# Will this change to a Trainium2 kernel pass its check?

The kernel runs 3 model parts in a row (whispd, granmoe, helium) on the 8 cores of one Trainium2 chip. It is written with Tile and Bass and kept as a source tree under src/, which a build step joins into one file. The check builds it, runs it in the instruction-level simulator with the race detector on, and compares the outputs with a reference. The source before the change passes.

## The change

~~~diff
--- a/src/schedule.py
+++ b/src/schedule.py
@@ -56,7 +56,9 @@
     cross_kv.values_copied(k, 0)
     qkv.queries(k, index)
     qkv.keys(k, index)
+    biases.values(k)
     qkv.values(k, index)
+    warm.spin(k, 4, bank=0)
     self_attn.scores(k)
     self_attn.maxima(k)
     cross_kv.turned(k, 1, index)
@@ -64,7 +66,7 @@
     consts.below_keys(k, 0, 4)
     warm.spin(k, 6, bank=0)
     self_attn.rows(k)
-    biases.values(k)
+    biases.values_kept(k)
     self_attn.shift(k)
     warm.spin(k, 5, bank=0)
     self_attn.mix(k)
--- a/src/whispd/biases.py
+++ b/src/whispd/biases.py
@@ -20,8 +20,9 @@
     for n, first in enumerate((B_CV, B_V)):
         last = row(k.pe, bank[:, 192 * n : 192 * n + 192], t.ones[0:1, 0:128], t.rows[0:1, first : first + 192], opens=n == 0)
     last.then_inc(k.sem("bias.pe"), 1)
+def values_kept(k):
     wait(k, k.dve, ("bias.pe", 2))
-    k.dve.tensor_copy(out=t.v_bias[:].rearrange("p n v -> p (n v)"), in_=bank[:, 0:384]).then_inc(k.sem("bias.dve"), 1)
+    k.dve.tensor_copy(out=k.t.v_bias[:].rearrange("p n v -> p (n v)"), in_=k.ps[1][:, 0:384]).then_inc(k.sem("bias.dve"), 1)
 def keys_out(k, out, bank, n, width, sem):
     t, dve = k.t, k.dve
     both = bank[0:E, 0 : 2 * width].rearrange("e (h r) -> e h r", h=2)
~~~

## Review

The change moves the bias matmuls of biases.values ahead of qkv.values and adds a warm.spin on bank 0, with the copy split into values_kept. What does src/schedule.py order around these lines?

~~~text
$ cat -n src/schedule.py | sed -n '1,80p'
1	from src import pace
2	from src.common import consts, exchange, stream, tables, vectors, warm
3	from src.common.order import wait
4	from src.granmoe import combine, experts, fold
5	from src.granmoe import loads as granmoe_loads
6	from src.granmoe import tokens as granmoe_tokens
7	from src.helium import attend, cache, output
8	from src.helium import loads as helium_loads
9	from src.helium import qkv as helium_qkv
10	from src.helium import tokens as helium_tokens
11	from src.whispd import biases, cross_attn, cross_kv, cross_q, handover, loads, mlp, norms, out_proj, qkv, self_attn
12	NORM = 32
13	def emit(k):
14	    every = loads.weights(k) + granmoe_loads.weights(k) + helium_loads.weights(k)
15	    pace.set(every)
16	    index = {load.name: i for i, load in enumerate(every)}
17	    enter(k, every)
18	    whispd(k, index)
19	    granmoe(k, index)
20	    helium(k, index)
21	    settle(k)
22	def enter(k, every):
23	    for name in ("gain", "keys"):
24	        vectors.fetch(k, k.act, name, loads.group(k, name))
25	    stream.issue(k, every)
26	    tables.logs(k)
27	    k.locate()
28	    wait(k, k.pe, ("consts.warm", 1))
29	    warm.spin(k, 32, bank=3, on=k.t.turn_all)
30	    vectors.fetch(k, k.pool, "values", loads.group(k, "values"))
31	    consts.emit(k)
32	    vectors.fetch(k, k.pool, "out", loads.below_x(k))
33	    exchange.meet(k)
34	    for name in ("cross", "mlp"):
35	        vectors.fetch(k, k.pool, name, loads.group(k, name))
36	def whispd(k, index):
37	    self_attention(k, index)
38	    cross_attention(k, index)
39	    feed_forward(k, index)
40	def self_attention(k, index):
41	    t = k.t
42	    wait(k, k.pe, ("consts.pool", 1), ("consts.dve", 2))
43	    norms.statistics(k, index)
44	    norms.normalize(k)
45	    cross_kv.turned(k, 0, index)
46	    cross_kv.lifted(k, 0)
47	    norms.first_gains(k)
48	    norms.turn_in(k)
49	    cross_kv.product_keys(k, 0, index)
50	    qkv.seed(k)
51	    biases.keys(k)
52	    consts.around_values(k)
53	    biases.keys_kept(k)
54	    cross_kv.keys_copied(k, 0)
55	    cross_kv.product_values(k, 0, index)
56	    cross_kv.values_copied(k, 0)
57	    qkv.queries(k, index)
58	    qkv.keys(k, index)
59	    qkv.values(k, index)
60	    self_attn.scores(k)
61	    self_attn.maxima(k)
62	    cross_kv.turned(k, 1, index)
63	    cross_kv.lifted(k, 1)
64	    consts.below_keys(k, 0, 4)
65	    warm.spin(k, 6, bank=0)
66	    self_attn.rows(k)
67	    biases.values(k)
68	    self_attn.shift(k)
69	    warm.spin(k, 5, bank=0)
70	    self_attn.mix(k)
71	    cross_kv.product_keys(k, 1, index)
72	    warm.spin(k, 8, bank=3)
73	    self_attn.turned(k)
74	    cross_kv.keys_copied(k, 1)
75	    out_proj.gather(k, "heads", t.mix_t, t.mix_all, ("self.dve", 7))
76	    source_tiles(k, index)
77	    out_proj.project(k, "heads", index, "wo", t.mix_all)
78	def source_tiles(k, index):
79	    for i in range(1, 6):
80	        if i < 5:
~~~

Lines 56 to 77 show that biases.values sits after self_attn.rows today and would move before qkv.values. What does src/whispd/biases.py write, wait on and increment in values and in keys?

~~~text
$ cat -n src/whispd/biases.py | sed -n '1,50p'
1	from src.common.kinds import ADD
2	from src.common.matmul import row
3	from src.common.order import wait
4	from src.whispd.config import B_CK, B_CV, B_K, B_V, E
5	def keys(k):
6	    t, bank = k.t, k.ps[5]
7	    for n, first in enumerate((B_CK, B_K)):
8	        for h in range(3):
9	            at, column = E if h == 1 else 0, 3 * n + h
10	            last = row(k.pe, bank[at : at + E, column : column + 1], t.rows[0:1, first + h * E : first + h * E + E], t.ones[0:1, 0:1], opens=column < 2)
11	    last.then_inc(k.sem("bias.pe"), 1)
12	def keys_kept(k):
13	    wait(k, k.dve, ("bias.pe", 1))
14	    by_head = k.ps[5][:, 0:6].rearrange("e (n h) -> e n h", n=2)
15	    for some, heads in ((slice(0, E), slice(0, 3, 2)), (slice(E, 2 * E), slice(1, 2))):
16	        k.dve.tensor_copy(out=k.t.k_bias[some, :, heads], in_=by_head[some, :, heads]).then_inc(k.sem("bias.dve"), 1)
17	def values(k):
18	    t, bank = k.t, k.ps[1]
19	    wait(k, k.pe, ("vec.values", 32))
20	    for n, first in enumerate((B_CV, B_V)):
21	        last = row(k.pe, bank[:, 192 * n : 192 * n + 192], t.ones[0:1, 0:128], t.rows[0:1, first : first + 192], opens=n == 0)
22	    last.then_inc(k.sem("bias.pe"), 1)
23	    wait(k, k.dve, ("bias.pe", 2))
24	    k.dve.tensor_copy(out=t.v_bias[:].rearrange("p n v -> p (n v)"), in_=bank[:, 0:384]).then_inc(k.sem("bias.dve"), 1)
25	def keys_out(k, out, bank, n, width, sem):
26	    t, dve = k.t, k.dve
27	    both = bank[0:E, 0 : 2 * width].rearrange("e (h r) -> e h r", h=2)
28	    wide = t.k_bias[0:E, n, 0:3:2].rearrange("e (h o) -> e h o", o=1).broadcast_to([E, 2, width])
29	    dve.tensor_tensor(out=out[:, 0:3:2, :], in0=both, in1=wide, op=ADD).then_inc(sem, 1)
30	    dve.tensor_scalar(out=out[:, 1, :], in0=bank[E : 2 * E, 0:width], scalar1=t.k_bias[E : 2 * E, n, 1:2], scalar2=None, op0=ADD).then_inc(sem, 1)
~~~

Lines 17 to 24 show the matmuls write k.ps[1] columns 0 to 383 after vec.values reaches 32, and a DVE copy reads them. The projections qkv.queries, qkv.keys and qkv.values lie around the moved matmuls; which banks do they write, and what do they wait on and increment?

~~~text
$ cat -n src/whispd/qkv.py | sed -n '1,70p'
1	from src.common.kinds import ds
2	from src.common.matmul import chain, row
3	from src.common.order import wait
4	from src.common.prenorm import ORDER, ready
5	from src.common.stream import need
6	from src.whispd import biases
7	from src.whispd.config import B_Q, E, ROWS
8	def pair_and_third(bank, n):
9	    return ((bank[:, 0:n], slice(0, 2 * E)), (bank[0:E, n : 2 * n], slice(2 * E, 3 * E)))
10	def seed(k):
11	    wait(k, k.pe, ("vec.keys", 48))
12	    for i, (out, cols) in enumerate(pair_and_third(k.ps[4], ROWS)):
13	        row(k.pe, out, k.t.rows[0:1, B_Q + cols.start : B_Q + cols.stop], k.t.ones[0:1, 0:ROWS], opens=i == 0)
14	def queries(k, index):
15	    t, act, bank = k.t, k.sem("qkv.act"), k.ps[4]
16	    need(k, k.pe, index, "wq.0")
17	    mine = ds(k.at.pe_rows, ROWS)
18	    for out, cols in pair_and_third(bank, ROWS):
19	        for c in ORDER:
20	            if cols.start == 0:
21	                ready(k, k.pe, "ln_a", c)
22	            last = chain(k.pe, out, [(t.wq[:, c, cols], t.h_t[:, c, mine])])
23	    last.then_inc(k.sem("qkv.pe"), 1)
24	    k.act.wait_ge(k.sem("qkv.pe"), 1)
25	    k.act.copy(out=t.queries[0:E, 0:3:2, :], in_=bank[0:E, 0 : 2 * ROWS].rearrange("e (h q) -> e h q", h=2)).then_inc(act, 1)
26	    k.act.copy(out=t.queries[0:E, 1, :], in_=bank[E : 2 * E, 0:ROWS]).then_inc(act, 1)
27	def keys(k, index):
28	    t, pe = k.t, k.pe
29	    need(k, pe, index, "wk.0")
30	    for i, (out, cols) in enumerate(pair_and_third(k.ps[2], 2 * ROWS)):
31	        last = chain(pe, out, [(t.wk[:, c, cols], t.h_t[:, c, :]) for c in range(6)], opens=i == 0)
32	    last.then_inc(k.sem("qkv.pe"), 1)
33	    wait(k, k.dve, ("qkv.pe", 2), ("bias.dve", 2))
34	    biases.keys_out(k, t.keys[0:E], k.ps[2], 1, 2 * ROWS, k.sem("qkv.dve"))
35	def values(k, index):
36	    t, pe, bank = k.t, k.pe, k.ps[3]
37	    need(k, pe, index, "wv.0")
38	    for j in range(2):
39	        last = chain(pe, bank[0:ROWS, j * 192 : j * 192 + 192], [(t.h_t[:, c, j * 96 : j * 96 + 96], t.wv[:, c, :]) for c in range(6)], opens=j == 0)
40	    last.then_inc(k.sem("qkv.pe"), 1)
41	    k.act.wait_ge(k.sem("qkv.pe"), 3)
42	    k.act.copy(out=t.values[:, :, :, 0:E], in_=bank[0:ROWS, 0:384].rearrange("r (j h e) -> r j h e", j=2, h=3)).then_inc(k.sem("qkv.act"), 1)
~~~

The scores, maxima and rows of self_attn come between the moved matmuls and the copy, shift and mix after the copy. Which banks do they write and read, and on which engines?

~~~text
$ cat -n src/whispd/self_attn.py | sed -n '1,80p'
1	from src.common import softmax
2	from src.common.kinds import ds
3	from src.common.matmul import chain
4	from src.common.order import wait
5	from src.common.transpose import turn
6	from src.whispd.config import E, HEADS, ROWS, SCALE, WIDE
7	SHIFTED = (4, 2)
8	def scores(k):
9	    t, ps, pe = k.t, k.ps, k.pe
10	    ident = t.ident[0:ROWS, 0:ROWS]
11	    wait(k, pe, ("consts.pool", 3), ("consts.dve", 3), ("qkv.act", 2), ("qkv.dve", 2))
12	    for bank, heads in ((4, (0, 1)), (2, (2,))):
13	        n = len(heads)
14	        wide = t.mask[:, ds(k.at.pe_mask, 192)].rearrange("q (o r) -> q o r", o=1).broadcast_to([ROWS, n, 192])
15	        chain(pe, ps[bank][0:ROWS, 0 : n * 192].rearrange("q (h r) -> q h r", h=n), [(ident, wide)], opens=True)
16	        for i, h in enumerate(heads):
17	            last = chain(pe, ps[bank][0:ROWS, i * 192 : i * 192 + 192], [(t.queries[:, h, :], t.keys[:, h, :])])
18	        last.then_inc(k.sem("self.pe"), 1)
19	def maxima(k):
20	    t, ps = k.t, k.ps
21	    done, dve = k.sem("self.pe"), k.sem("self.dve")
22	    k.dve.wait_ge(done, 1)
23	    softmax.negated_max(k.dve, t.neg[:, 0:2], ps[4][0:ROWS, 0:384].rearrange("q (h r) -> q h r", h=2)).then_inc(dve, 1)
24	    k.dve.wait_ge(done, 2)
25	    softmax.negated_max(k.dve, t.neg[:, 2:3], ps[2][0:ROWS, 0:192]).then_inc(dve, 1)
26	def rows(k):
27	    t, ps, pe = k.t, k.ps, k.pe
28	    done = k.sem("self.pe")
29	    wait(k, pe, ("self.dve", 2))
30	    for h in range(HEADS):
31	        last = softmax.max_row(pe, ps[5][E : E + 1, h * 96 : h * 96 + 96], t.neg[:, h : h + 1], t.ident)
32	    last.then_inc(done, 1)
33	    k.act.wait_ge(done, 3)
34	    k.act.copy(out=t.queries[E : E + 1], in_=ps[5][E : E + 1, 0:288].rearrange("e (h q) -> e h q", h=3)).then_inc(k.sem("self.act"), 1)
35	def shift(k):
36	    t, ps, pe = k.t, k.ps, k.pe
37	    done = k.sem("self.pe")
38	    strip = t.mask_t[:].rearrange("r j q -> r (j q)")
39	    for j, bank in enumerate(SHIFTED):
40	        hidden = strip[:, ds(k.at.pe_mask + 96 * j, 96)].rearrange("r (o q) -> r o q", o=1).broadcast_to([ROWS, HEADS, 96])
41	        chain(pe, ps[bank][0:ROWS, 0:288].rearrange("r (h q) -> r h q", h=3), [(t.ident[0:ROWS, 0:ROWS], hidden)], opens=True)
42	    wait(k, pe, ("self.act", 1))
43	    for j, bank in enumerate(SHIFTED):
44	        for h in range(HEADS):
45	            last = chain(pe, ps[bank][0:ROWS, h * 96 : h * 96 + 96], [(t.keys[:, h, j * 96 : j * 96 + 96], t.queries[:, h, :])])
46	        last.then_inc(done, 1)
47	        k.act.wait_ge(done, 4 + j)
48	        softmax.weights(k.act, t.probs[:, j, :], ps[bank][0:ROWS, 0:288], SCALE).then_inc(k.sem("self.act"), 1)
49	def mix(k):
50	    t, ps, pe = k.t, k.ps, k.pe
51	    done = k.sem("self.pe")
52	    wait(k, pe, ("qkv.act", 3))
53	    for j in range(2):
54	        wait(k, pe, ("self.act", 2 + j))
55	        for h in range(HEADS):
56	            last = chain(pe, ps[5][0:ROWS, h * WIDE : h * WIDE + WIDE], [(t.probs[:, j, h * 96 : h * 96 + 96], t.values[:, j, h, :])], opens=j == 0 and h == 0)
57	    last.then_inc(done, 1)
58	    wait(k, k.dve, ("self.pe", 6), ("bias.dve", 3))
59	    mixed = ps[5][0:ROWS, 0 : HEADS * WIDE].rearrange("q (h e) -> q h e", h=HEADS)
60	    softmax.divide(k.dve, t.mixed[:].rearrange("q (h e) -> q h e", h=HEADS), mixed, t.inverse[:], k.sem("self.dve"), 2, t.v_bias[0:ROWS, 1, :])
61	def turned(k):
62	    t, done = k.t, k.sem("self.pe")
63	    wait(k, k.pe, ("self.dve", 6))
64	    turn(k.pe, [(k.pb[4][0:32, j * 96 : j * 96 + 96], t.mixed[:, j:192:6]) for j in range(6)], t.ident).then_inc(done, 1)
65	    k.dve.wait_ge(done, 7)
66	    k.dve.tensor_copy(out=t.mix_t[:], in_=k.pb[4][0:32, 0:576]).then_inc(k.sem("self.dve"), 1)
~~~

self_attn.py shows banks 4, 2 and 5 in scores, maxima, rows, shift and mix, on PE, DVE and act; qkv.py shows banks 4, 2 and 3. Hazards opened: bank 1 or bank 0 shared with cross_kv or norms, DVE's wait bias.pe 1 overtaken by the second increment, PE blocked on vec.values. Which banks do KEYS, VALUES and turned use in cross_kv.py?

~~~text
$ cat -n src/whispd/cross_kv.py | sed -n '1,60p'
1	from src.common import exchange
2	from src.common.matmul import chain
3	from src.common.order import wait
4	from src.common.stream import need
5	from src.common.transpose import turn
6	from src.whispd import biases
7	from src.whispd.config import E, HEADS, WIDE
8	from src.whispd.qkv import pair_and_third
9	OWN = 6
10	PIECES = ((0, 2, 0), (2, 4, 1), (4, 5, 1), (5, 6, 1))
11	ARRIVED = [2 * exchange.ACROSS * sum(n == m for _, _, m in PIECES) for n in (0, 1)]
12	KEYS = (6, 0, 6, 5, 6, 5)
13	VALUES = (0, 2, 3, 2, 3, 2)
14	def values(t, i):
15	    return t.values_c[:, i, 0 : HEADS * WIDE].rearrange("p (h e) -> p h e", h=HEADS)
16	def turned(k, i, index):
17	    t = k.t
18	    need(k, k.pe, index, f"mem.{(0, 1, 1, 3, 3, 3)[i]}")
19	    wait(k, k.pe, ("kv.mem_t", i))
20	    turn(k.pe, [(k.pb[7][:, c * 128 : c * 128 + 128], t.mem[:, i, c:768:6]) for c in range(6)], t.ident).then_inc(k.sem("kv.turned"), 1)
21	def lifted(k, i):
22	    t = k.t
23	    wait(k, k.act, ("kv.turned", i + 1), ("kv.pv", max(i - 1, 0)))
24	    k.act.copy(out=t.mem_t[:, i % 2], in_=k.pb[7][:, 0:768].rearrange("p (c r) -> p c r", c=6)).then_inc(k.sem("kv.mem_t"), 1)
25	def product_keys(k, i, index):
26	    t, ps, mem_t = k.t, k.ps[KEYS[i]], k.t.mem_t[:, i % 2]
27	    if i == 0:
28	        need(k, k.pe, index, "wck.0")
29	    wait(k, k.pe, ("kv.keys", max(2 * i - 2, 0)), ("kv.mem_t", i + 1))
30	    for n, (out, cols) in enumerate(pair_and_third(ps, 128)):
31	        last = chain(k.pe, out, [(t.wck[:, c, cols], mem_t[:, c, :]) for c in range(6)], opens=n == 0)
32	    last.then_inc(k.sem("kv.pk"), 1)
33	def product_values(k, i, index):
34	    t, mem_t = k.t, k.t.mem_t[:, i % 2]
35	    if i == 0:
36	        need(k, k.pe, index, "wcv.0")
37	    wait(k, k.pe, ("kv.vals", max(i - 1, 0)), ("kv.mem_t", i + 1))
38	    chain(k.pe, k.ps[VALUES[i]][:, 0:192], [(mem_t[:, c, :], t.wcv[:, c, :]) for c in range(6)], opens=True).then_inc(k.sem("kv.pv"), 1)
39	def keys_copied(k, i):
40	    wait(k, k.dve, ("kv.pk", i + 1), ("bias.dve", 2))
41	    biases.keys_out(k, k.t.keys_c[0:E, i], k.ps[KEYS[i]], 0, 128, k.sem("kv.keys"))
42	def values_copied(k, i):
43	    wait(k, k.act, ("kv.pv", i + 1), *((("consts.dve", 3),) if i == 0 else ()))
44	    by_head = k.ps[VALUES[i]][:, 0:192].rearrange("r (h e) -> r h e", h=HEADS)
45	    k.act.copy(out=values(k.t, i)[:, :, 0:E], in_=by_head).then_inc(k.sem("kv.vals"), 1)
46	def piece(k, n):
47	    t, (lo, hi, count) = k.t, PIECES[n]
48	    wait(k, k.pool, ("kv.keys", 2 * hi), ("kv.vals", hi))
49	    flat = lambda ap: ap.rearrange("p i h e -> p (i h e)")
50	    exchange.across_halves(k, f"kv.in{count}", [
51	        (flat(t.keys_c[0:E, OWN + lo : OWN + hi]), flat(t.keys_c[0:E, lo:hi])),
52	        tuple(t.values_c[:, a + lo : a + hi].rearrange("p i w -> p (i w)") for a in (OWN, 0)),
53	    ])
~~~

Norms and transposes precede the moved matmuls; which banks does norms.py write and read?

~~~text
$ cat -n src/whispd/norms.py | sed -n '1,75p'
1	from src.common import prenorm
2	from src.common.order import wait
3	from src.common.stream import need
4	from src.whispd import config as c
5	from src.whispd.out_proj import residual
6	def _of(k, first):
7	    return k.t.gains[:, first : first + 6]
8	def _tiles(k):
9	    return [[(k.t.x[0:96, i, lo : lo + 384], lo, []) for lo in (0, 384)] for i in range(2)]
10	def statistics(k, index):
11	    need(k, k.dve, index, "x")
12	    prenorm.statistics(k, "ln_a", _tiles(k))
13	def normalize(k):
14	    prenorm.normalize(k, "ln_a", _tiles(k))
15	def first_gains(k):
16	    t = k.t
17	    k.dve.wait_ge(k.sem("vec.gain"), 32)
18	    k.dve.tensor_copy(out=t.gains[:, 0:12], in_=t.gains_in[:, 0:12]).then_inc(k.sem("gains.dve"), 1)
19	def turn_in(k):
20	    t = k.t
21	    k.dve.wait_ge(k.sem("gains.dve"), 1)
22	    k.act.wait_ge(k.sem("gains.dve"), 1)
23	    ready = [[("ln_a.dve", 8 + 2 * i), ("consts.pool", 1)] for i in range(2)]
24	    prenorm.transposed(k, "ln_a", 2, _of(k, c.GAIN_A), _of(k, c.BIAS_A), 2, t.h_t, ready)
25	def other_gains(k):
26	    wait(k, k.dve, ("vec.cross", 48), ("vec.mlp", 80))
27	    k.dve.tensor_copy(out=k.t.gains[:, 12:36], in_=k.t.gains_in[:, 12:36]).then_inc(k.sem("gains.dve"), 1)
28	    k.dve.wait_ge(k.sem("gains.dve"), 2)
29	    k.act.wait_ge(k.sem("gains.dve"), 2)
30	def before_cross(k):
31	    wait(k, k.pe, ("kv.vals", 6))
32	    prenorm.residual(k, "ln_c", residual(k, "heads"), _of(k, c.GAIN_C), _of(k, c.BIAS_C), 2, k.t.h_t[:, :, 0:96])
33	def before_mlp(k):
34	    prenorm.residual(k, "ln_m", residual(k, "heads2"), _of(k, c.GAIN_M), _of(k, c.BIAS_M), 2, k.t.h_t[:, :, 0:96])
~~~

cross_kv.py line 13 puts VALUES[0] in bank 0, written by product_values on PE and read by act at line 45, columns 0 to 191. The new warm.spin writes a range of bank 0 with its own operand. What does warm.py read by default, and does it wait or increment anything?

~~~text
$ cat -n src/common/warm.py | sed -n '1,20p'
1	def spin(k, count, bank=7, on=None):
2	    on = k.t.ident if on is None else on
3	    for _ in range(count):
4	        k.pe.matmul(k.ps[bank][:, 0:128], lhsT=on[:], rhs=on[:], start=True, stop=True, skip_group_check=True)
~~~

warm.py line 4 writes columns 0 to 127 and waits on nothing. Which banks and waits does prenorm.py use in transposed and ready?

~~~text
$ cat -n src/common/prenorm.py | sed -n '1,80p'
1	from src.common import warm
2	from src.common.kinds import ADD, FN, MUL, SUB
3	from src.common.order import wait
4	from src.common.transpose import turn
5	EPS = 1e-5
6	def statistics(k, name, tiles):
7	    t, d = k.t, k.sem(name + ".dve")
8	    for i, tile in enumerate(tiles):
9	        for j, (src, _, waits) in enumerate(tile):
10	            wait(k, k.dve, *waits)
11	            k.dve.bn_stats(out=t.ln_stats[:, i, j, :], in_=src).then_inc(d, 1)
12	        k.dve.wait_ge(d, 3 * i + 2)
13	        k.dve.bn_aggr(out=t.ln_mean[:, i, :], in_=t.ln_stats[:, i].rearrange("p a b -> p (a b)")).then_inc(d, 1)
14	        rstd(k, name, i)
15	def rstd(k, name, i):
16	    t, a = k.t, k.sem(name + ".act")
17	    wait(k, k.act, (name + ".dve", 3 * i + 3))
18	    k.act.activation(out=t.ln_rstd[:, i : i + 1], in_=t.ln_mean[:, i, 1:2], func=FN.Ln, bias=EPS).then_inc(a, 1)
19	    k.act.wait_ge(a, 2 * i + 1)
20	    k.act.activation(out=t.ln_rstd[:, i : i + 1], in_=t.ln_rstd[:, i : i + 1], func=FN.Exp, scale=-0.5).then_inc(a, 1)
21	def normalize(k, name, tiles):
22	    t, d = k.t, k.sem(name + ".dve")
23	    for i, tile in enumerate(tiles):
24	        k.dve.wait_ge(k.sem(name + ".act"), 2 * i + 2)
25	        for src, first, _ in tile:
26	            xn = t.xn[:, i, first : first + src.shape[-1]]
27	            k.dve.tensor_scalar(out=xn, in0=src, scalar1=t.ln_mean[:, i, 0:1], scalar2=t.ln_rstd[:, i : i + 1], op0=SUB, op1=MUL).then_inc(d, 1)
28	def normalize_banks(k, name, tile):
29	    t, d = k.t, k.sem(name + ".dve")
30	    (one, _, _), (two, first, _) = tile
31	    k.dve.wait_ge(k.sem(name + ".act"), 2)
32	    k.dve.scalar_tensor_tensor(out=t.ln_shift[:], in0=t.ln_mean[:, 0, 0:1], scalar=-1.0, in1=t.ln_rstd[:, 0:1], op0=MUL, op1=MUL).then_inc(d, 1)
33	    k.dve.tensor_scalar(out=t.xn[:, 0, 0:first], in0=one, scalar1=t.ln_mean[:, 0, 0:1], scalar2=t.ln_rstd[:, 0:1], op0=SUB, op1=MUL).then_inc(d, 1)
34	    wait(k, k.act, (name + ".dve", 4))
35	    k.act.activation(out=t.xn[:, 0, first:768], in_=two, func=FN.Identity, scale=t.ln_rstd[:, 0:1], bias=t.ln_shift[:, 0:1]).then_inc(k.sem(name + ".act"), 1)
36	def transposed(k, name, m, gain, bias, bank, out, ready_at):
37	    t, rows = k.t, 96 * m
38	    for i in range(m):
39	        if i:
40	            warm.spin(k, 3, bank=1)
41	        wait(k, k.pe, *ready_at[i])
42	        for part in (0, 1):
43	            dst = k.pb[bank + part]
44	            last = turn(k.pe, [(dst[:, c * rows + i * 96 : c * rows + i * 96 + 96], t.xn[:, i, 3 * part + c : 768 : 6]) for c in range(3)], t.ident)
45	            if i == m - 1:
46	                last.then_inc(k.sem(name + ".pe"), 1)
47	    k.dve.wait_ge(k.sem(name + ".pe"), 1)
48	    for c in range(3):
49	        src = k.pb[bank][:, c * rows : (c + 1) * rows]
50	        k.dve.tensor_scalar(out=out[:, c, :], in0=src, scalar1=gain[:, c : c + 1], scalar2=bias[:, c : c + 1], op0=MUL, op1=ADD).then_inc(k.sem(name + ".lo"), 1)
51	    k.act.wait_ge(k.sem(name + ".pe"), 2)
52	    for c in range(3, 6):
53	        src = k.pb[bank + 1][:, (c - 3) * rows : (c - 2) * rows]
54	        k.act.activation(out=out[:, c, :], in_=src, func=FN.Identity, scale=gain[:, c : c + 1], bias=bias[:, c : c + 1]).then_inc(k.sem(name + ".hi"), 1)
55	def residual(k, name, tile, gain, bias, bank, out):
56	    statistics(k, name, [tile])
57	    normalize_banks(k, name, tile)
58	    transposed(k, name, 1, gain, bias, bank, out, [[(name + ".dve", 5), (name + ".act", 3)]])
59	ORDER = (0, 3, 1, 4, 2, 5)
60	def ready(k, engine, name, c):
61	    engine.wait_ge(k.sem(name + (".lo" if c < 3 else ".hi")), c % 3 + 1)
~~~

The act read at cross_kv.py line 45 raises kv.vals. Which lines of src/ wait on kv.vals, and does one of them stand on PE before the new spin?

~~~text
$ grep -rnE 'kv\.vals|qkv\.act|consts\.dve|kv\.pv' src
src/pace.py:4:    ("wup.5", 8, (("kv.vals", 6),)),
src/schedule.py:42:    wait(k, k.pe, ("consts.pool", 1), ("consts.dve", 2))
src/common/consts.py:5:    t, dve, pool, d = k.t, k.dve, k.pool, k.sem("consts.dve")
src/common/consts.py:19:    wait(k, pool, ("consts.dve", 1))
src/common/consts.py:27:    k.dve.memset(k.t.values_c[:, 0:6, 64:208], 1.0).then_inc(k.sem("consts.dve"), 1)
src/common/consts.py:31:    t, dve, d = k.t, k.dve, k.sem("consts.dve")
src/common/consts.py:37:    wait(k, dve, ("consts.dve", 7))
src/common/consts.py:39:    wait(k, dve, ("consts.dve", 8))
src/whispd/cross_attn.py:44:    wait(k, k.pe, ("cross.exp", u - 1) if u >= 2 else ("kv.vals", 6))
src/whispd/cross_kv.py:23:    wait(k, k.act, ("kv.turned", i + 1), ("kv.pv", max(i - 1, 0)))
src/whispd/cross_kv.py:37:    wait(k, k.pe, ("kv.vals", max(i - 1, 0)), ("kv.mem_t", i + 1))
src/whispd/cross_kv.py:38:    chain(k.pe, k.ps[VALUES[i]][:, 0:192], [(mem_t[:, c, :], t.wcv[:, c, :]) for c in range(6)], opens=True).then_inc(k.sem("kv.pv"), 1)
src/whispd/cross_kv.py:43:    wait(k, k.act, ("kv.pv", i + 1), *((("consts.dve", 3),) if i == 0 else ()))
src/whispd/cross_kv.py:45:    k.act.copy(out=values(k.t, i)[:, :, 0:E], in_=by_head).then_inc(k.sem("kv.vals"), 1)
src/whispd/cross_kv.py:48:    wait(k, k.pool, ("kv.keys", 2 * hi), ("kv.vals", hi))
src/whispd/handover.py:26:    wait(k, k.pe, ("consts.dve", 7))
src/whispd/self_attn.py:11:    wait(k, pe, ("consts.pool", 3), ("consts.dve", 3), ("qkv.act", 2), ("qkv.dve", 2))
src/whispd/self_attn.py:52:    wait(k, pe, ("qkv.act", 3))
src/whispd/qkv.py:15:    t, act, bank = k.t, k.sem("qkv.act"), k.ps[4]
src/whispd/qkv.py:42:    k.act.copy(out=t.values[:, :, :, 0:E], in_=bank[0:ROWS, 0:384].rearrange("r (j h e) -> r j h e", j=2, h=3)).then_inc(k.sem("qkv.act"), 1)
src/whispd/norms.py:31:    wait(k, k.pe, ("kv.vals", 6))
src/granmoe/experts.py:45:    wait(k, k.pe, ("consts.dve", 9), ("hand.act", 1), ("hand.dve", 1))
~~~

No listed wait on kv.vals or qkv.act stands on PE between the first values product and the new spin: self_attn.py line 11 comes later and prenorm ready, as qkv.queries calls it, waits on ln_a.lo and ln_a.hi. The moved matmuls also lose consts.pool 3 and consts.dve 3 ahead of them. Which constants does consts.py write under those counts?

~~~text
$ cat -n src/common/consts.py | sed -n '1,45p'
1	from src.common.kinds import ADD, FREE, GE, NE
2	from src.common.order import wait
3	HIDDEN = -float(2**100)
4	def emit(k):
5	    t, dve, pool, d = k.t, k.dve, k.pool, k.sem("consts.dve")
6	    dve.memset(t.turn_all[:], 1.0).then_inc(k.sem("consts.warm"), 1)
7	    dve.memset(t.ident[:], 0.0)
8	    dve.memset(t.seat[0:96], 0.0)
9	    dve.memset(t.seat[96:97], 1.0)
10	    dve.memset(t.mask[:, 0:192], 0.0)
11	    dve.memset(t.mask[:, 192:288], HIDDEN)
12	    dve.memset(t.mask_t[:, 0:2, :], 0.0)
13	    dve.memset(t.mask_t[:, 2, :], HIDDEN).then_inc(d, 1)
14	    dve.memset(t.ones_col[:], 1.0)
15	    dve.memset(t.quarter[:], 0.25)
16	    for tensor, value in ((t.keys, 1.0), (t.queries, 0.0), (t.queries_c, 0.0)):
17	        dve.memset(tensor[64:128], value)
18	    dve.memset(t.ones[:], 1.0).then_inc(d, 1)
19	    wait(k, pool, ("consts.dve", 1))
20	    selects = ((t.ident[:], NE, 1, 128), (t.mask[:, 96:192], GE, 1, 96), (t.mask_t[:, 1, :], GE, -1, 96), (t.seat[0:96], NE, 1, 96))
21	    for step, (out, op, sign, n) in enumerate(selects):
22	        wait(k, pool, ("consts.pool", step))
23	        fill = 1.0 if op == NE else HIDDEN
24	        pool.affine_select(out=out, in_=out, compare_op=op, fill=fill, base=0, pattern=[[-sign, n]], channel_multiplier=sign).then_inc(k.sem("consts.pool"), 1)
25	def around_values(k):
26	    k.dve.memset(k.t.values[:, :, :, 64], 1.0)
27	    k.dve.memset(k.t.values_c[:, 0:6, 64:208], 1.0).then_inc(k.sem("consts.dve"), 1)
28	def below_keys(k, lo, hi):
29	    k.dve.memset(k.t.keys_c[64:128, lo:hi], 1.0).then_inc(k.sem("consts.below"), hi - lo)
30	def emit_folds(k):
31	    t, dve, d = k.t, k.dve, k.sem("consts.dve")
32	    with k.nc.allow_low_precision(reason="sums of one 1 and zeros"):
33	        for out, rows, n in ((t.fold24, 96, 24), (t.fold16, 128, 16), (t.fold3, 24, 3)):
34	            copies = t.ident[0:rows, 0:rows].rearrange("r (c i) -> r i c", i=n)
35	            dve.tensor_reduce(out=out[:], in_=copies, axis=FREE, op=ADD).then_inc(d, 1)
36	        dve.tensor_tensor(out=t.batch[:], in0=t.ident[0:64, 0:24], in1=t.ident[0:64, 32:56], op=ADD).then_inc(d, 1)
37	    wait(k, dve, ("consts.dve", 7))
38	    dve.memset(t.strip[:], 0.0).then_inc(d, 1)
39	    wait(k, dve, ("consts.dve", 8))
40	    dve.tensor_copy(out=t.strip[:, 168:192], in_=t.ident[0:24, 0:24]).then_inc(d, 1)
~~~

consts.py line 18 writes ones under consts.dve 2, which schedule.py line 42 awaits. The PE waits need wk.0 and wv.0 lie between the act copy and the spin. On which queue does stream.issue start them, and what does need wait on?

~~~text
$ cat -n src/common/stream.py | sed -n '1,45p'
1	RING = 8
2	class Load:
3	    def __init__(self, name, dst, src, after=(), ahead=RING):
4	        self.name, self.dst, self.src, self.after, self.ahead, self.even = name, dst, src, after, ahead, ahead
5	def slot(k, i):
6	    return k.sem(f"stream.{i % RING}")
7	def complete(k, engine, i):
8	    engine.wait_ge(slot(k, i), 16 * (i // RING + 1))
9	def issue(k, loads, first=0, end=None):
10	    for i, load in list(enumerate(loads))[first:end]:
11	        if load.even < load.ahead:
12	            before = i - load.even
13	            k.sp.wait_op(slot(k, before), _even_only(k, 16 * (before // RING + 1)), "sem-ge")
14	        for name, count in load.after:
15	            k.sp.wait_ge(k.sem(name), count)
16	        for before in sorted({i - load.ahead, i - RING}):
17	            if before >= 0:
18	                complete(k, k.sp, before)
19	        k.sp.dma_start(out=load.dst, in_=load.src).then_inc(slot(k, i), 16)
20	def _even_only(k, count):
21	    if not hasattr(k, "sp_counts"):
22	        k.sp_counts, k.sp_rank = {}, k.sp.partition_id()
23	    if count not in k.sp_counts:
24	        k.sp_counts[count] = k.sp.snap(count - k.sp_rank % 2 * count)
25	    return k.sp_counts[count]
26	def need(k, engine, index, name):
27	    complete(k, engine, index[name])
~~~

stream.issue runs on sp and waits on load.after and ring slots. Do the loads wq, wk and wv in whispd/loads.py carry an after that an act copy raises?

~~~text
$ cat -n src/whispd/loads.py | sed -n '1,75p'
1	from src.common.stream import Load
2	from src.common.vectors import as_row, by_partition
3	from src.whispd import config as c
4	GAINS = {"g_a": c.GAIN_A, "b_a": c.BIAS_A, "g_c": c.GAIN_C, "b_c": c.BIAS_C, "g_m": c.GAIN_M, "b_m": c.BIAS_M}
5	ROWS = {"b_q": c.B_Q, "b_k": c.B_K, "b_v": c.B_V, "b_ck": c.B_CK, "b_cv": c.B_CV, "b_cq": c.B_CQ, "b_co": c.B_CO, "b_up": c.B_UP, "b_down": c.B_DOWN}
6	def vector(k, name):
7	    src = k.ins["whispd_" + name]
8	    if name in GAINS:
9	        return k.t.gains_in[:, GAINS[name] : GAINS[name] + 6], by_partition(src[:], 6)
10	    return k.t.rows[0:1, ROWS[name] : ROWS[name] + src.shape[0]], as_row(src[:])
11	GROUPS = {
12	    "gain": ("g_a", "b_a"),
13	    "keys": ("b_q", "b_ck", "b_k"),
14	    "values": ("b_cv", "b_v"),
15	    "cross": ("g_c", "b_c", "b_cq"),
16	    "mlp": ("b_co", "g_m", "b_m", "b_up", "b_down"),
17	}
18	def group(k, name):
19	    return [vector(k, v) for v in GROUPS[name]]
20	def below_x(k):
21	    return [(k.t.x[96:97, i, :], as_row(k.ins["whispd_b_o"][:])) for i in range(2)]
22	def _rows(k, dst, name, pieces=1):
23	    w, src, n = getattr(k.t, dst), k.ins["whispd_" + name].rearrange("(p c) n -> p c n", c=6), 6 // pieces
24	    return [Load(f"{dst}.{i}", w[:, n * i : n * i + n, :], src[:, n * i : n * i + n, :]) for i in range(pieces)]
25	def weights(k):
26	    mem = k.ins["whispd_mem"].rearrange("(p i) d -> p i d", p=128)
27	    mem = [Load(f"mem.{a}", k.t.mem[:, a:b, :], mem[:, a:b, :]) for a, b in ((0, 1), (1, 3), (3, 6))]
28	    down = k.ins["whispd_w_down"].rearrange("(m p) n -> p m n", p=128)
29	    down = [Load(f"wdown.{m}", k.t.wdown[:, m, :], down[:, m, :]) for m in range(6)]
30	    return [
31	        Load("x", k.t.x[0:96], k.ins["whispd_x"].rearrange("(p r) d -> r p d", p=2)),
32	        mem[0],
33	        *_rows(k, "wck", "w_ck"),
34	        *_rows(k, "wcv", "w_cv"),
35	        *_rows(k, "wq", "w_q"),
36	        *_rows(k, "wk", "w_k"),
37	        *_rows(k, "wv", "w_v"),
38	        mem[1],
39	        mem[2],
40	        *_rows(k, "wo", "w_o", 6),
41	        *_rows(k, "wcq", "w_cq"),
42	        *_rows(k, "wco", "w_co", 6),
43	        *_rows(k, "wup", "w_up", 6),
44	        *down,
45	    ]
~~~

whispd/loads.py lines 31 to 37 list x, mem.0, wck, wcv, wq, wk and wv without an after, so these waits carry no act copy. Act's read of bank 0 at cross_kv.py line 45 has no wait on PE behind it before the new spin. The bias.pe wait stays open, because no printed detector line states its rule. How does the check end on the changed kernel?

## Verdict

1. The change moves the bias matmuls ahead of qkv.values, leaves their copy behind self_attn.rows, and adds a four-matmul spin on bank 0 after qkv.values.
2. Bank 0: VALUES[0] is 0 (cross_kv.py 13). PE writes columns 0 to 191 (line 38); act reads them at lines 44 to 45 and raises kv.vals. warm.py 4 writes columns 0 to 127 with no wait.
3. Before the change, the first bank 0 spin (schedule.py 65) followed scores, where PE waits for qkv.act 2 (self_attn.py 11). Act raises that (qkv.py 25, 26) after the kv.vals copy.
4. Now the spin precedes scores. After line 38, PE waits for loads (qkv.py 16, 29, 37), ln_a.lo and ln_a.hi (prenorm.py 61), and vec.values. The loads carry no after (loads.py 31 to 37); act raises ln_a.hi in turn_in, before its copy. Nothing orders spin behind copy: a data race.
5. Ones: written under consts.dve 2 (consts.py 18), awaited at schedule.py 42; closed. vec.values is fetched at schedule.py 30, ahead of pool's wait in consts.emit; closed.
6. Bank 1: the copy still waits for bias.pe 2; other users of bank 1 are open.
7. DVE's wait for bias.pe 1 can now be passed by the second increment; both come from PE (biases.py 11, 22). The detector's rule was not read, so this stays open, but likely harmless.
8. Bank 0 weighs most and fires.

Forecast: data race.

## The check

~~~text
tile_stack_whispd_granmoe_helium.py: 47 modules, 1776 lines
E   concourse.bass_interp.WorkerRaceCondition: Worker process crashed during simulation: 1 (exit code 1), 2 (exit code 1), 3 (exit code 1), 4 (exit code 1), 5 (exit code 1), 6 (exit code 1), 7 (exit code 1), 8 (exit code 1)
E   Worker 1 raised bass_rust.PsumBankConflict: PSUM bank conflict (core 0): PE WRITE(banks) and the earlier Activation READ(banks) both use PSUM bank 0, partitions 0-31, and nothing orders them: the earlier instruction is Activation instruction #14 and engine PE is only synchronized with Activation instructions through #13. Two engines may not access one 2048-byte PSUM bank within the same 32-partition quadrant at the same time, reads included and whether or not their bytes overlap (here partitions 0-127 on Activation and 0-127 on PE): the bank is one single-ported RAM per partition and the hardware does not arbitrate. On trn2 the NEFF runs to completion and NRT reports TRAINIUM_NC_ERROR_TYPE_PSUM_COLLISION (NRT_EXEC_COMPLETED_WITH_ERR, code 1004), a colliding read can return corrupted data and a colliding Activation or DVE write is mostly dropped; measured for every pairing of a PE write, an Activation read or write and a DVE read or write in one block, clean across quadrants and across banks. Order the two with a semaphore wait, or put them on different banks. (neuron-cc's schedul
E   Prior Instruction I-758 : ACT TensorCopy wait:S[consts.dve]>=3 out=[dt.bfloat16@timed_kernel/values_c_141_set:[[2496, 128], [65, 3], [1, 64]]] in=[dt.float32@banks_set:[[4096, 128], [1, 192]]]  update:S[kv.vals]++1 layer=timed_kernel
E   Current Instruction I-816 :  PE Matmult out=[dt.float32@banks_set:[[4096, 128], [1, 128]]] in=[dt.bfloat16@timed_kernel/ident_94_set:[[128, 128], [1, 128]], dt.bfloat16@timed_kernel/ident_94_set:[[128, 128], [1, 128]]] start_tensor_calc=True stop_tensor_calc=True tile_size=(128, 128) tile_position=(0, 0)  layer=timed_kernel
E   Prior READ AP: PhysicalAccessPattern(ap=[[4096, 128], [1, 192]], offset=0, dtype=dt.float32, dynamic_ap_info=None, memref='banks', memsetref='banks_set', shape_register=None, bass_ap=None)
E   Current WRITE AP: PhysicalAccessPattern(ap=[[4096, 128], [1, 128]], offset=0, dtype=dt.float32, dynamic_ap_info=None, memref='banks', memsetref='banks_set', shape_register=None, bass_ap=None)
E   Prior Instruction Traceback:
E     File "test_sim_stack_whispd_granmoe_helium.py", line 1161, in test_tile_stack_whispd_granmoe_helium
E       _rtest()
E     File "test_sim_stack_whispd_granmoe_helium.py", line 867, in test_tile_stack_whispd_granmoe_helium
E       _ret = tile_stack_whispd_granmoe_helium_kernel(tc, ins, outs)
E     File "src/main.py:24, in tile_stack_whispd_granmoe_helium_kernel
E       schedule__emit(k)
E     File "src/schedule.py:18, in schedule__emit
E       schedule__whispd(k, index)
E     File "src/schedule.py:37, in schedule__whispd
E       schedule__self_attention(k, index)
E     File "src/schedule.py:56, in schedule__self_attention
E       whispd_cross_kv__values_copied(k, 0)
E     File "src/whispd/cross_kv.py:45, in whispd_cross_kv__values_copied
E       k.act.copy(out=whispd_cross_kv__values(k.t, i)[:, :, 0:whispd_config__E], in_=by_head).then_inc(k.sem("kv.vals"), 1)
E   Current Instruction Traceback:
E     File "test_sim_stack_whispd_granmoe_helium.py", line 1161, in test_tile_stack_whispd_granmoe_helium
E       _rtest()
E     File "test_sim_stack_whispd_granmoe_helium.py", line 867, in test_tile_stack_whispd_granmoe_helium
E       _ret = tile_stack_whispd_granmoe_helium_kernel(tc, ins, outs)
E     File "src/main.py:24, in tile_stack_whispd_granmoe_helium_kernel
E       schedule__emit(k)
E     File "src/schedule.py:18, in schedule__emit
E       schedule__whispd(k, index)
E     File "src/schedule.py:37, in schedule__whispd
E       schedule__self_attention(k, index)
E     File "src/schedule.py:61, in schedule__self_attention
E       common_warm__spin(k, 4, bank=0)
E     File "src/common/warm.py:4, in common_warm__spin
E       k.pe.matmul(k.ps[bank][:, 0:128], lhsT=on[:], rhs=on[:], start=True, stop=True, skip_group_check=True)
E   (The other workers' errors are in this exception's `raised`, and on stderr.)
1 failed
~~~

## Finding the cause

The message names PE's spin at schedule.py line 61 and act's read at cross_kv.py line 45 in bank 0, with no order. Bank 7 is the default of spin and holds the turned blocks of cross_kv. Which lines of src/whispd name bank 7 or bank 1 by index, by variable or by tuple?

~~~text
$ grep -rnE 'ps\[1\]|p[sb]\[7\]|bank=7|bank=1|spin\(k, [A-Za-z0-9]+\)|, 7\)|\(7,|, 1\)\)|p[sb]\[[a-z]' src/whispd
src/whispd/cross_attn.py:12:SHIFTED = (5, 7)
src/whispd/cross_attn.py:79:    scores(k, 7)
src/whispd/cross_attn.py:101:        mixed = by_head(k.ps[bank][0:ROWS, 0 : HEADS * WIDE])[:, some, :]
src/whispd/cross_attn.py:106:        turn(k.pe, [(k.pb[bank][0:32, j * 96 : j * 96 + 96], t.mixed[:, 3 * n + j : 192 : 6]) for j in range(3)], t.ident).then_inc(k.sem("cross.turned"), 1)
src/whispd/cross_attn.py:108:        k.dve.tensor_copy(out=t.mix_t2[:, 288 * n : 288 * n + 288], in_=k.pb[bank][0:32, 0:288]).then_inc(k.sem("cross.mix_t"), 1)
src/whispd/cross_q.py:9:    wait(k, k.pe, ("vec.cross", 48), ("self.dve", 7))
src/whispd/cross_kv.py:10:PIECES = ((0, 2, 0), (2, 4, 1), (4, 5, 1), (5, 6, 1))
src/whispd/cross_kv.py:20:    turn(k.pe, [(k.pb[7][:, c * 128 : c * 128 + 128], t.mem[:, i, c:768:6]) for c in range(6)], t.ident).then_inc(k.sem("kv.turned"), 1)
src/whispd/cross_kv.py:24:    k.act.copy(out=t.mem_t[:, i % 2], in_=k.pb[7][:, 0:768].rearrange("p (c r) -> p c r", c=6)).then_inc(k.sem("kv.mem_t"), 1)
src/whispd/handover.py:26:    wait(k, k.pe, ("consts.dve", 7))
src/whispd/handover.py:29:            last = chain(k.pe, k.ps[bank][:, OWN * s : OWN * s + OWN], [(t.slices[:, first : first + 127 * step + 1 : step], t.fold24[:])], opens=s == 0)
src/whispd/handover.py:32:        k.dve.tensor_copy(out=t.own_t[:, lo:hi, :].rearrange("p s j -> p (s j)"), in_=k.ps[bank][:, 0 : OWN * (hi - lo)]).then_inc(k.sem("hand.t"), 1)
src/whispd/handover.py:37:        chain(k.pe, k.ps[bank][0:OWN, 0 : hi - lo], [(t.fold24[:], t.slices[:, lo:hi])], opens=True).then_inc(k.sem("hand.pe"), 1)
src/whispd/handover.py:42:    k.dve.tensor_copy(out=t.own[:, 512:768], in_=k.ps[1][0:OWN, 0:256]).then_inc(k.sem("hand.dve"), 1)
src/whispd/mlp.py:34:        k.act.mul(k.t.quarter_x[:, lo:hi], k.ps[bank][0:ROWS, 0 : hi - lo], 0.25).then_inc(k.sem("mlp.quarter"), 1)
src/whispd/biases.py:13:    wait(k, k.dve, ("bias.pe", 1))
src/whispd/biases.py:18:    t, bank = k.t, k.ps[1]
src/whispd/biases.py:25:    k.dve.tensor_copy(out=k.t.v_bias[:].rearrange("p n v -> p (n v)"), in_=k.ps[1][:, 0:384]).then_inc(k.sem("bias.dve"), 1)
src/whispd/self_attn.py:12:    for bank, heads in ((4, (0, 1)), (2, (2,))):
src/whispd/self_attn.py:15:        chain(pe, ps[bank][0:ROWS, 0 : n * 192].rearrange("q (h r) -> q h r", h=n), [(ident, wide)], opens=True)
src/whispd/self_attn.py:17:            last = chain(pe, ps[bank][0:ROWS, i * 192 : i * 192 + 192], [(t.queries[:, h, :], t.keys[:, h, :])])
src/whispd/self_attn.py:41:        chain(pe, ps[bank][0:ROWS, 0:288].rearrange("r (h q) -> r h q", h=3), [(t.ident[0:ROWS, 0:ROWS], hidden)], opens=True)
src/whispd/self_attn.py:42:    wait(k, pe, ("self.act", 1))
src/whispd/self_attn.py:45:            last = chain(pe, ps[bank][0:ROWS, h * 96 : h * 96 + 96], [(t.keys[:, h, j * 96 : j * 96 + 96], t.queries[:, h, :])])
src/whispd/self_attn.py:48:        softmax.weights(k.act, t.probs[:, j, :], ps[bank][0:ROWS, 0:288], SCALE).then_inc(k.sem("self.act"), 1)
src/whispd/self_attn.py:65:    k.dve.wait_ge(done, 7)
src/whispd/out_proj.py:14:        chain(k.pe, k.ps[bank][0:ROWS, 0 : hi - lo], [(k.t.seat[:], x[:, ds(k.at.pe_half + lo, hi - lo)])], opens=True)
src/whispd/out_proj.py:18:        row(k.pe, k.ps[bank][0:ROWS, 0 : hi - lo], k.t.ones[0:1, 0:96], k.t.rows[0:1, B_CO + lo : B_CO + hi])
src/whispd/out_proj.py:29:        chain(k.pe, k.ps[bank][0:ROWS, 0 : hi - lo], [(mixed[:, j, :], w[:, j, lo:hi]) for j in range(6)]).then_inc(k.sem(name + ".pe"), 1)
src/whispd/out_proj.py:31:    return [(k.ps[bank][0:ROWS, 0 : hi - lo], lo, [(name + ".pe", bank + 1)]) for bank, lo, hi in HALVES]
~~~

The shared modules also run in the prologue, before self_attention. Which lines of src/common touch a PSUM bank?

~~~text
$ grep -rnE '\.ps\b|\.pb\b|warm\.spin' src/common
src/common/warm.py:4:        k.pe.matmul(k.ps[bank][:, 0:128], lhsT=on[:], rhs=on[:], start=True, stop=True, skip_group_check=True)
src/common/context.py:9:        self.ps, self.pb = arena.banks(psum)
src/common/prenorm.py:40:            warm.spin(k, 3, bank=1)
src/common/prenorm.py:43:            dst = k.pb[bank + part]
src/common/prenorm.py:49:        src = k.pb[bank][:, c * rows : (c + 1) * rows]
src/common/prenorm.py:53:        src = k.pb[bank + 1][:, (c - 3) * rows : (c - 2) * rows]
~~~

The wait at out_proj.py line 11 includes bias.dve 3. Which banks does out_proj.py write and read?

~~~text
$ cat -n src/whispd/out_proj.py | sed -n '1,45p'
1	from src.common import exchange
2	from src.common.kinds import ds
3	from src.common.matmul import chain, row
4	from src.common.order import wait
5	from src.common.stream import need
6	from src.whispd.config import B_CO, ROWS
7	HALVES = ((0, 0, 512), (1, 512, 768))
8	COPY = {"heads": 1, "heads2": 2}
9	def seed_x(k, index):
10	    need(k, k.pe, index, "x")
11	    wait(k, k.pe, ("vec.out", 32), ("consts.pool", 4), ("bias.dve", 3), ("kv.keys", 4))
12	    x = k.t.x[:].rearrange("q p d -> q (p d)")
13	    for bank, lo, hi in HALVES:
14	        chain(k.pe, k.ps[bank][0:ROWS, 0 : hi - lo], [(k.t.seat[:], x[:, ds(k.at.pe_half + lo, hi - lo)])], opens=True)
15	def seed_bias(k):
16	    wait(k, k.pe, ("vec.mlp", 80), ("ln_c.dve", 5), ("ln_c.act", 3))
17	    for bank, lo, hi in HALVES:
18	        row(k.pe, k.ps[bank][0:ROWS, 0 : hi - lo], k.t.ones[0:1, 0:96], k.t.rows[0:1, B_CO + lo : B_CO + hi])
19	def gather(k, name, src, out, after):
20	    wait(k, k.pool, after, ("consts.pool", 4))
21	    exchange.within_half(k, name, lambda g, member: (out[32 * g : 32 * g + 32].rearrange("p j q -> p (j q)"), src[:]), COPY[name])
22	def project(k, name, index, weights, mixed):
23	    w = getattr(k.t, weights)
24	    for i in range(6):
25	        need(k, k.pe, index, f"{weights}.{i}")
26	    exchange.landed(k, k.pe, name, exchange.SENT)
27	    wait(k, k.pe, ("own", COPY[name]))
28	    for bank, lo, hi in HALVES:
29	        chain(k.pe, k.ps[bank][0:ROWS, 0 : hi - lo], [(mixed[:, j, :], w[:, j, lo:hi]) for j in range(6)]).then_inc(k.sem(name + ".pe"), 1)
30	def residual(k, name):
31	    return [(k.ps[bank][0:ROWS, 0 : hi - lo], lo, [(name + ".pe", bank + 1)]) for bank, lo, hi in HALVES]
~~~

The patch has to keep the placement the change chose. Which lines of src/schedule.py now carry the moved call and the new spin?

~~~text
$ cat -n src/schedule.py | sed -n '40,95p'
40	def self_attention(k, index):
41	    t = k.t
42	    wait(k, k.pe, ("consts.pool", 1), ("consts.dve", 2))
43	    norms.statistics(k, index)
44	    norms.normalize(k)
45	    cross_kv.turned(k, 0, index)
46	    cross_kv.lifted(k, 0)
47	    norms.first_gains(k)
48	    norms.turn_in(k)
49	    cross_kv.product_keys(k, 0, index)
50	    qkv.seed(k)
51	    biases.keys(k)
52	    consts.around_values(k)
53	    biases.keys_kept(k)
54	    cross_kv.keys_copied(k, 0)
55	    cross_kv.product_values(k, 0, index)
56	    cross_kv.values_copied(k, 0)
57	    qkv.queries(k, index)
58	    qkv.keys(k, index)
59	    biases.values(k)
60	    qkv.values(k, index)
61	    warm.spin(k, 4, bank=0)
62	    self_attn.scores(k)
63	    self_attn.maxima(k)
64	    cross_kv.turned(k, 1, index)
65	    cross_kv.lifted(k, 1)
66	    consts.below_keys(k, 0, 4)
67	    warm.spin(k, 6, bank=0)
68	    self_attn.rows(k)
69	    biases.values_kept(k)
70	    self_attn.shift(k)
71	    warm.spin(k, 5, bank=0)
72	    self_attn.mix(k)
73	    cross_kv.product_keys(k, 1, index)
74	    warm.spin(k, 8, bank=3)
75	    self_attn.turned(k)
76	    cross_kv.keys_copied(k, 1)
77	    out_proj.gather(k, "heads", t.mix_t, t.mix_all, ("self.dve", 7))
78	    source_tiles(k, index)
79	    out_proj.project(k, "heads", index, "wo", t.mix_all)
80	def source_tiles(k, index):
81	    for i in range(1, 6):
82	        if i < 5:
83	            cross_kv.turned(k, i + 1, index)
84	            cross_kv.lifted(k, i + 1)
85	        if i > 1:
86	            cross_kv.product_keys(k, i, index)
87	            cross_kv.keys_copied(k, i)
88	        cross_kv.product_values(k, i, index)
89	        cross_kv.values_copied(k, i)
90	        if i < 5:
91	            consts.below_keys(k, 2 * i + 2, 2 * i + 4)
92	        if i == 2:
93	            out_proj.seed_x(k, index)
94	        if i != 2:
95	            cross_kv.piece(k, max(i - 2, 0))
~~~

The greps show bank 7 written by turned on PE and read by lifted on act at cross_kv.py lines 20 and 24, and later by cross_attn.py; the names in shared prologue lines add no other user before. Bank 1 is next written by seed_x, which waits for bias.dve 3 at out_proj.py line 11. Does the check pass with the new spin in bank 7?

PsumBankConflict names PE's matmul of warm.spin(k, 4, bank=0) at schedule.py line 61 against act's copy at cross_kv.py line 45, which reads bank 0, because VALUES[0] is 0. PE's first wait for anything act does after that copy is qkv.act 2 in scores (self_attn.py line 11), which the spin now precedes; the old first spin on bank 0 came after it. The change's new spin line set it off. In bank 7 the earlier blocks are written by PE in turned(0) and read by act in lifted(0), whose kv.mem_t 1 PE awaits in product_keys (cross_kv.py line 29). The next writer there, turned(1), is PE too. The spin keeps its place and count and adds no wait.

~~~diff
--- a/src/schedule.py
+++ b/src/schedule.py
@@ -58,7 +58,7 @@
     qkv.keys(k, index)
     biases.values(k)
     qkv.values(k, index)
-    warm.spin(k, 4, bank=0)
+    warm.spin(k, 4, bank=7)
     self_attn.scores(k)
     self_attn.maxima(k)
     cross_kv.turned(k, 1, index)
~~~

The conflict on bank 0 should be gone and the check likely passes. The least certain point is DVE's wait for bias.pe 1, which PE's second increment may now overtake; both increments come from one engine, so a semaphore race is unlikely.

~~~text
tile_stack_whispd_granmoe_helium.py: 47 modules, 1776 lines
Relative error of output 0 in the simulator: 4.685e-03
Relative error of output 1 in the simulator: 5.387e-03
Relative error of output 2 in the simulator: 6.358e-03
1 passed
~~~

## Why

In src/whispd/cross_kv.py VALUES[0] is 0, so act reads bank 0 in values_copied(0). The change put warm.spin(k, 4, bank=0) ahead of self_attn.scores, where PE waits for qkv.act 2, which act reaches after that copy. Nothing then ordered PE's write behind act's read; the missing order, forecast as a data race, came out as PsumBankConflict on bank 0. The passing run altered only that spin's bank, from 0 to 7; act's read of bank 7 in lifted(0) raises kv.mem_t, which PE awaits at 1 in product_keys(0), before the spin.

To carry away: in the source before the change and the version that passed, spins between values_copied(0) and self_attn.mix followed a PE wait for a count act reaches at or after its earlier read of that bank; the spin that failed did not.

Read before the verdict: src/schedule.py:1-80, src/whispd/biases.py:1-50, src/whispd/qkv.py:1-70, src/whispd/self_attn.py:1-80, src/whispd/cross_kv.py:1-60, src/whispd/norms.py:1-75, src/common/warm.py:1-20, src/common/prenorm.py:1-80, src/common/consts.py:1-45, src/common/stream.py:1-45, src/whispd/loads.py:1-75.
